# Will this change to a Trainium2 kernel pass its check?

The kernel runs 3 model parts in a row (pe, gru, lumina) on the 8 cores of one Trainium2 chip. It is written with Tile and Bass and kept as a source tree under src/, which a build step joins into one file. The check builds it, runs it in the instruction-level simulator with the race detector on, and compares the outputs with a reference. The source before the change passes.

## The change

~~~diff
--- a/src/common/banks.py
+++ b/src/common/banks.py
@@ -39,6 +39,7 @@
     ("l_score", (0, 1, 2), "l_att", "l_att", ()),
     ("l_max", (3, 4, 6), "l_att", "l_att", ()),
     ("l_out", (3, 4, 5), "l_att", "l_att", ("l_max",)),
+    ("l_turn", (3, 4), "l_att", "l_att", ("l_max", "l_out")),
     ("l_row", (7, 2), "l_att", "l_att", ("l_score",)),
     ("warm_att", (7,), "l_att", "l_att", ("l_row",)),
     ("early", (7,), "l_att", "l_att", ("l_row", "warm_att")),
--- a/src/common/softmax.py
+++ b/src/common/softmax.py
@@ -42,18 +42,9 @@
     k.act.after(*probs_free)
     ring.read[u] = (k.act, k.act.mark(nc.scalar.activation(out=probs, in_=ps, func=ACT.Exp, scale=scale)))
     return ring.read[u][1]
-def value_unit(k, out, values, probs, probs_mark, first, last):
-    k.pe.after(k.act, probs_mark)
-    return k.pe.mark(k.nc.tensor.matmul(out, lhsT=values, rhs=probs, start=first, stop=last))
 def weigh_unit(k, out, values, probs, mark, first, last):
     k.pe.after(k.act, mark)
     for t in range(out.shape[1]):
         inst = k.nc.tensor.matmul(out[:, t], lhsT=probs[:, t * P : (t + 1) * P], rhs=values, start=first and t == 0, stop=last, skip_group_check=True)
     return inst
-def halves(odd):
-    return (slice(64, 128), slice(0, 64)) if odd else (slice(0, 64), slice(64, 128))
-def log(k, out, sums):
-    return k.nc.scalar.activation(out=out, in_=sums, func=ACT.Ln)
-def inverse(k, out, logs):
-    return k.nc.scalar.activation(out=out, in_=logs, func=ACT.Exp, scale=-1.0)
 
--- a/src/lumina/attention.py
+++ b/src/lumina/attention.py
@@ -1,10 +1,11 @@
 from src.common import banks, softmax
 from src.common.names import ACT, AXIS, P
 from src.lumina.config import HEADS, SCALE, TILES, TOKENS
-BANKS_MAX, BANKS_ROW, BANKS_SCORE, BANKS_OUT = (banks.of(n) for n in ("l_max", "l_row", "l_score", "l_out"))
-def run(k, turns, v, beside, idle, spare):
+BANKS_MAX, BANKS_ROW, BANKS_SCORE, BANKS_OUT, BANKS_TURN = (banks.of(n) for n in ("l_max", "l_row", "l_score", "l_out", "l_turn"))
+EACH = 65
+def run(k, turns, v, beside, spare):
     nc, sb = k.nc, k.sb
-    maxima, rows, probs, done = {}, {}, {}, {}
+    maxima, rows, probs, divided = {}, {}, {}, {}
     turns[2].hold(k.pe)
     for h in range(HEADS):
         ps = sb.bank(BANKS_MAX[h])
@@ -35,22 +36,22 @@
     for h in range(HEADS):
         k.pe.after(k.dve, spared if h == HEADS - 1 else maxima[h])
         beside(h)
+        out = sb.bank(BANKS_OUT[h])[:, 0 : TILES * EACH].rearrange("p (t e) -> p t e", e=EACH)
         for t in range(TILES):
-            done[h] = softmax.value_unit(k, sb.bank(BANKS_OUT[h])[:, 0:TOKENS], sb.l_va[:, t, h], sb.l_PT[:, h, t], probs[h], t == 0, t == TILES - 1)
-    idle()
+            inst = softmax.weigh_unit(k, out, sb.l_va[:, t, h, 0:EACH], sb.l_PT[:, h, t], probs[h], t == 0, t == TILES - 1)
+        k.dve.after(k.pe, k.pe.mark(inst))
+        rec = sb.l_rec[:, h]
+        k.dve.chain(nc.vector.reciprocal(rec, out[:, :, 64]))
+        divided[h] = k.dve.mark(nc.vector.tensor_mul(sb.l_mixt[:, :, 64 * h : 64 * h + 64], out[:, :, 0:64], rec.unsqueeze(2).broadcast_to([P, TILES, 64])))
     mixed = {}
-    for group in ((0, 1), (2,)):
-        slot = group[0] // 2
-        for h in group:
-            mine, sums = softmax.halves(h == 1)
-            k.act.after(k.pe, done[h])
-            inst = softmax.log(k, sb.l_lnr[mine, slot], sb.bank(BANKS_OUT[h])[sums, 0:TOKENS])
-        k.act.chain(inst)
-        rows = slice(0, 64 * len(group))
-        k.dve.after(k.act, k.act.mark(softmax.inverse(k, sb.l_rl[rows, slot], sb.l_lnr[rows, slot])))
-        for h in group:
-            mine = softmax.halves(h == 1)[0]
-            k.dve.after(k.pe, done[h])
-            mixed[h] = k.dve.mark(nc.vector.tensor_mul(sb.l_mix[mine, h // 2], sb.bank(BANKS_OUT[h])[mine, 0:TOKENS], sb.l_rl[mine, slot]))
+    for slot, (heads, line, copy) in enumerate((((0, 1), k.act, nc.scalar.copy), ((2,), k.dve, nc.vector.tensor_copy))):
+        rows, cols = slice(0, 64 * len(heads)), slice(64 * heads[0], 64 * heads[-1] + 64)
+        ps = sb.bank_bf(BANKS_TURN[slot])[rows, 0:TOKENS]
+        k.pe.after(k.dve, divided[heads[-1]])
+        for t in range(TILES):
+            inst = nc.tensor.transpose(ps[:, t * P : (t + 1) * P], sb.l_mixt[:, t, cols], sb.k_ident[:, :])
+        line.after(k.pe, k.pe.mark(inst))
+        mark = line.mark(copy(sb.l_mix[rows, slot], ps))
+        mixed |= {h: (line, mark) for h in heads}
     return mixed
 
--- a/src/lumina/enter.py
+++ b/src/lumina/enter.py
@@ -50,6 +50,6 @@
     k.pool.after(k.pool, k.pool.n)
     nc.gpsimd.memset(sb.l_qa[64:128, :, :], 0.0)
     k.pool.chain(nc.gpsimd.memset(sb.l_ka[64:128, :, :], 1.0))
-    k.pool.chain(nc.gpsimd.memset(sb.l_va[:, :, :, :], 1.0))
+    k.pool.chain(nc.gpsimd.memset(sb.l_va[:, :, :, 64:65], 1.0))
     return k.pool.mark(nc.gpsimd.memset(sb.l_w_o[64:128, 1], 0.0))
 
--- a/src/lumina/layer.py
+++ b/src/lumina/layer.py
@@ -20,8 +20,7 @@
     def make(self):
         self.mark = self.turn()
 def weigh_heads(k, turns, v, early, spare):
-    mixed = attention.run(k, turns, v, early.seed, early.make, spare)
-    early.keep()
+    mixed = attention.run(k, turns, v, early.seed, spare)
     output.partials(k, mixed)
     return mixed
 def middle(k, x, idle, fill):
--- a/src/lumina/output.py
+++ b/src/lumina/output.py
@@ -13,7 +13,7 @@
         if m >= 4 and chunk == 0:
             k.pe.after(*spreads[m - 4])
         for h in ((0, 1), (2,))[chunk]:
-            k.pe.after(k.dve, mixed[h])
+            k.pe.after(*mixed[h])
         w = sb.l_w_o[:, chunk, m * P : (m + 1) * P]
         return nc.tensor.matmul(banks_of(m), lhsT=w, rhs=sb.l_mix[:, chunk], start=chunk == 0, stop=chunk == 1)
     for m in range(4):
--- a/src/lumina/plan.py
+++ b/src/lumina/plan.py
@@ -45,10 +45,10 @@
     ("l_t2", V0 + 29184, (P, 3, 256), BF, "l_qkv", "l_qkv"),
     ("l_qa", W_DN + 19456, (P, 3, 256), BF, "gru", "l_att"),
     ("l_ka", W_DN + 20992, (P, 3, 256), BF, "gru", "l_att"),
-    ("l_va", W_DN + 22528, (P, 2, 3, 128), BF, "gru", "l_att"),
+    ("l_va", W_DN + 22528, (P, 2, 3, 66), BF, "gru", "l_att"),
     ("l_PT", V0 + 35328, (P, 3, 2, 256), BF, "l_att", "l_att"),
-    ("l_lnr", V0 + 38400, (P, 2, 256), F32, "l_att", "l_att"),
-    ("l_rl", V0 + 40448, (P, 2, 256), F32, "l_att", "l_att"),
+    ("l_mixt", V0 + 38400, (P, 2, 192), BF, "l_att", "l_att"),
+    ("l_rec", V0 + 40448, (P, 3, 2), F32, "l_att", "l_att"),
     ("l_m2", V0 + 42496, (P, 6), BF, "l_att", "l_att"),
     ("l_mix", V0 + 42528, (P, 2, 256), BF, "l_in", "l_wo"),
     ("l_send", V0 + 43552, (P, 8, 12, 32), BF, "l_wo", "l_down"),
--- a/src/lumina/project.py
+++ b/src/lumina/project.py
@@ -45,10 +45,7 @@
     nc, sb = k.nc, k.sb
     ps = sb.bank(BANKS_V[t])[:, 0:192]
     k.act.after(k.pe, mark)
-    for head in range(3):
-        at = 64 * (head % 2)
-        inst = nc.scalar.copy(sb.l_va[:, t, head, at : at + 64], ps[:, 64 * head : 64 * head + 64])
-    return k.act.mark(inst)
+    return k.act.mark(nc.scalar.copy(sb.l_va[:, t, :, 0:64], ps.rearrange("p (h f) -> p h f", f=64)))
 def turn(k, i, mark):
     return rope.add(k, mark, BANKS[i], TOKENS, k.sb.l_t1[:, i], k.sb.l_t2[:, i], packs(k)[i][1])
 def angled(k, i, normed):
--- a/src/schedule.py
+++ b/src/schedule.py
@@ -45,11 +45,13 @@
         early, shifted, early_rows = gru.Early(k, g), [], []
         k.pe.after(k.pool, blanked)
         mixed = lumina.weigh_heads(k, turns, v, early, lambda: mlp.output_chunk(k, y, 7, seventh.ps, seventh.mark))
-        sixth = mlp.LateChunk(k, 6, banks.of("down_late"), [(k.dve, mixed[2])])
+        sixth = mlp.LateChunk(k, 6, banks.of("down_late"), [mixed[2]])
         def send_early():
             free = (k.act, k.act.n), (k.dve, k.dve.n)
+            early.make()
+            early.keep()
+            sixth.some(8)
             mark = early.rows()
-            sixth.some(16)
             shifted.append(mlp_of_lumina.shift_columns(k, free))
             k.pe.after(*mark)
             early_rows.append(mark)
~~~

## Review

The change replaces the value matmul of attention with a transposed form, and adds a bank entry l_turn and tiles l_mixt and l_rec. First question: how does src/lumina/attention.py order its banks, marks and engines before the change?

~~~text
$ cat -n src/lumina/attention.py | sed -n '1,60p'
1	from src.common import banks, softmax
2	from src.common.names import ACT, AXIS, P
3	from src.lumina.config import HEADS, SCALE, TILES, TOKENS
4	BANKS_MAX, BANKS_ROW, BANKS_SCORE, BANKS_OUT = (banks.of(n) for n in ("l_max", "l_row", "l_score", "l_out"))
5	def run(k, turns, v, beside, idle, spare):
6	    nc, sb = k.nc, k.sb
7	    maxima, rows, probs, done = {}, {}, {}, {}
8	    turns[2].hold(k.pe)
9	    for h in range(HEADS):
10	        ps = sb.bank(BANKS_MAX[h])
11	        for t in range(TILES):
12	            inst = nc.tensor.matmul(ps[:, t * TOKENS : (t + 1) * TOKENS], lhsT=sb.l_qa[:, h, t * P : (t + 1) * P], rhs=sb.l_ka[:, h], start=True, stop=True)
13	        k.dve.after(k.pe, k.pe.mark(inst))
14	        maxima[h] = k.dve.mark(nc.vector.reduce_max(out=sb.l_m2[:, 2 * h : 2 * h + 2], in_=ps.rearrange("p (t n) -> p t n", t=TILES), axis=AXIS.X))
15	    ring = softmax.Pass(BANKS_ROW)
16	    def row(h):
17	        copier = (k.act, k.act, k.dve)[h]
18	        rows[h] = copier, softmax.max_rows(k, sb.l_m2[:, 2 * h : 2 * h + 2], maxima[h], TILES, ring, sb.l_qa[64:65, h], copier)
19	    def score(h):
20	        ps = sb.bank(BANKS_SCORE[h])
21	        k.pe.after(*rows[h])
22	        for t in range(TILES):
23	            inst = nc.tensor.matmul(ps[:, t * TOKENS : (t + 1) * TOKENS], lhsT=sb.l_ka[:, h, t * P : (t + 1) * P], rhs=sb.l_qa[:, h], start=True, stop=True)
24	        k.act.after(k.pe, k.pe.mark(inst))
25	        probs[h] = k.act.mark(nc.scalar.activation(out=sb.l_PT[:, h].rearrange("p t n -> p (t n)"), in_=ps, func=ACT.Exp, scale=SCALE))
26	    k.pe.after(k.act, v)
27	    row(0)
28	    row(1)
29	    score(0)
30	    row(2)
31	    spare()
32	    spared = k.dve.n
33	    score(1)
34	    score(2)
35	    for h in range(HEADS):
36	        k.pe.after(k.dve, spared if h == HEADS - 1 else maxima[h])
37	        beside(h)
38	        for t in range(TILES):
39	            done[h] = softmax.value_unit(k, sb.bank(BANKS_OUT[h])[:, 0:TOKENS], sb.l_va[:, t, h], sb.l_PT[:, h, t], probs[h], t == 0, t == TILES - 1)
40	    idle()
41	    mixed = {}
42	    for group in ((0, 1), (2,)):
43	        slot = group[0] // 2
44	        for h in group:
45	            mine, sums = softmax.halves(h == 1)
46	            k.act.after(k.pe, done[h])
47	            inst = softmax.log(k, sb.l_lnr[mine, slot], sb.bank(BANKS_OUT[h])[sums, 0:TOKENS])
48	        k.act.chain(inst)
49	        rows = slice(0, 64 * len(group))
50	        k.dve.after(k.act, k.act.mark(softmax.inverse(k, sb.l_rl[rows, slot], sb.l_lnr[rows, slot])))
51	        for h in group:
52	            mine = softmax.halves(h == 1)[0]
53	            k.dve.after(k.pe, done[h])
54	            mixed[h] = k.dve.mark(nc.vector.tensor_mul(sb.l_mix[mine, h // 2], sb.bank(BANKS_OUT[h])[mine, 0:TOKENS], sb.l_rl[mine, slot]))
55	    return mixed
~~~

The diff adds l_turn to the bank table. Question: what do the entries of src/common/banks.py mean, and which check do they pass through when l_turn lists l_max and l_out?

~~~text
$ cat -n src/common/banks.py | sed -n '1,80p'
1	from src.common.stages import STAGES
2	ROWS = (
3	    ("tile", (0, 1), "start", "qkv", ()),
4	    ("q", (2,), "start", "qkv", ()),
5	    ("k", (3,), "start", "qkv", ()),
6	    ("pair", (4, 5), "start", "qkv", ()),
7	    ("v", (6,), "start", "qkv", ()),
8	    ("spare", (7,), "start", "qkv", ()),
9	    ("max", (0, 1, 2), "att", "att", ()),
10	    ("max_first", (1, 2, 3, 4), "att", "att", ("max",)),
11	    ("score", (3, 4, 5), "att", "att", ("max_first",)),
12	    ("out", (6, 7), "att", "att", ()),
13	    ("own", (1, 2), "att", "att", ("max", "max_first")),
14	    ("wo0", (0,), "att", "att", ("max",)),
15	    ("norm0", (1, 2), "att", "att", ("max", "max_first", "own")),
16	    ("wo1", (0,), "wo", "wo", ()),
17	    ("norm1", (1, 2), "wo", "wo", ()),
18	    ("up0", (3, 4, 0, 1), "wo", "up", ("wo1", "norm1")),
19	    ("wo2", (5,), "wo", "wo", ()),
20	    ("norm2", (6, 7), "wo", "wo", ()),
21	    ("up", (2, 5, 6, 7), "up", "up", ()),
22	    ("down", (0, 1, 2, 3), "down", "down", ()),
23	    ("rows0", (4, 7), "gru_out", "gru_out", ()),
24	    ("gate_rx", (0, 1), "gru", "gru", ()),
25	    ("gate_z", (2, 3), "gru", "gru", ()),
26	    ("gate_h", (4,), "gru", "gru", ()),
27	    ("state", (5, 6), "down", "gru", ()),
28	    ("warm_gru", (7,), "gru", "gru", ()),
29	    ("shift", (7, 3), "gru", "gru", ("gate_z", "warm_gru")),
30	    ("angles", (1,), "gru", "gru", ("gate_rx",)),
31	    ("late", (1, 3), "gru", "gru_out", ("gate_rx", "gate_z", "shift", "angles")),
32	    ("norm_x", (0, 2), "gru_out", "l_in", ()),
33	    ("rows1_late", (5,), "gru_out", "l_in", ()),
34	    ("down_last", (5,), "l_in", "l_qkv", ("rows1_late",)),
35	    ("warm_in", (3,), "l_in", "l_in", ()),
36	    ("pack", (0, 1, 2), "l_qkv", "l_qkv", ()),
37	    ("mean", (3, 4), "l_qkv", "l_qkv", ()),
38	    ("l_v", (6, 7), "l_qkv", "l_qkv", ()),
39	    ("l_score", (0, 1, 2), "l_att", "l_att", ()),
40	    ("l_max", (3, 4, 6), "l_att", "l_att", ()),
41	    ("l_out", (3, 4, 5), "l_att", "l_att", ("l_max",)),
42	    ("l_row", (7, 2), "l_att", "l_att", ("l_score",)),
43	    ("warm_att", (7,), "l_att", "l_att", ("l_row",)),
44	    ("early", (7,), "l_att", "l_att", ("l_row", "warm_att")),
45	    ("part", (0, 1, 2, 6), "l_wo", "l_wo", ()),
46	    ("sum", (7, 0), "l_wo", "l_wo", ("part",)),
47	    ("rows1_early", (3,), "l_wo", "l_wo", ()),
48	    ("l_norm", (3, 4), "l_wo", "l_wo", ("rows1_early",)),
49	    ("down_late", (5,), "l_wo", "l_wo", ()),
50	    ("shift2", (6,), "l_wo", "l_wo", ("part",)),
51	    ("warm_wo2", (6,), "l_wo", "l_wo", ("part", "shift2")),
52	    ("rows0_late", (7,), "l_wo", "l_wo", ("sum",)),
53	    ("gate", (0, 2, 3, 5), "l_ff", "l_ff", ()),
54	    ("gated", (1, 6, 4, 7), "l_ff", "l_ff", ()),
55	    ("part2", (0, 1, 2, 6), "l_down", "l_down", ()),
56	    ("sum2", (3, 4, 2, 6), "l_down", "l_down", ("part2",)),
57	    ("rows2", (5, 7, 0, 1), "l_down", "l_down", ("part2",)),
58	)
59	def checked(rows):
60	    stage, table = STAGES.index, {}
61	    for i, (name, banks, first, last, _) in enumerate(rows):
62	        for other, others, a, b, _ in rows[:i]:
63	            meet = stage(first) <= stage(b) and stage(a) <= stage(last) and set(banks) & set(others)
64	            assert not meet or other in rows[i][4], (other, name)
65	        table[name] = banks
66	    return table
67	TABLE = checked(ROWS)
68	def of(name):
69	    banks = TABLE[name]
70	    return banks[0] if len(banks) == 1 else banks
~~~

The diff changes l_va and puts l_mixt and l_rec at the old offsets of l_lnr and l_rl. Question: which tiles of src/lumina/plan.py lie near l_va, l_mixt, l_rec and l_mix, and in which spans?

~~~text
$ cat -n src/lumina/plan.py | sed -n '1,75p'
1	from src.common.names import BF, F32, P
2	from src.pe.plan import A0, W_DN
3	W0 = 68608
4	V0 = 4096
5	L0, L1 = A0, A0 + 29184 + 18048
6	ROWS = (
7	    ("l_w_qkv", W0, (P, 12, 576), BF, "down", "l_qkv"),
8	    ("l_w_o", W0 + 13824, (P, 2, 1536), BF, "down", "l_wo"),
9	    ("l_w_mod", W_DN, (P, 12, 1152), BF, "start", "qkv"),
10	    ("l_w_gate", W0 + 47616, (P, 12, 512), BF, "gru", "l_ff"),
11	    ("l_w_up", W0 + 59904, (P, 12, 512), BF, "gru", "l_ff"),
12	    ("l_w_down", W0 + 72192, (P, 4, 1536), BF, "gru", "l_down"),
13	    ("l_silu", 3264, (P, 12), BF, "start", "wo"),
14	    ("l_modown", 3296, (P, 9), F32, "start", "gru"),
15	    ("l_mod", 3360, (P, 8, 9), F32, "start", "end"),
16	    ("l_g1", 3648, (P, 12), F32, "start", "end"),
17	    ("l_g2", 3712, (P, 12), F32, "start", "end"),
18	    ("l_th", 3776, (P, 12), F32, "start", "gru"),
19	    ("l_c0", 3872, (P, 12), F32, "start", "gru"),
20	    ("l_nT", L0 + 25856, (P, 6, 32), BF, "l_in", "l_in"),
21	    ("l_cx", L0 + 26240, (P, 6, 32), F32, "l_in", "l_in"),
22	    ("l_sqx", L0 + 27008, (P, 6, 32), BF, "l_in", "l_in"),
23	    ("l_rx", L0 + 27392, (P, 2, 32), F32, "l_in", "l_in"),
24	    ("l_nall", L0 + 7680, (P, 8, 6, 32), BF, "up", "l_qkv"),
25	    ("l_sh", 3936, (P, 12), BF, "start", "end"),
26	    ("l_brow", W0 + 22272, (P, 576), BF, "gru", "l_qkv"),
27	    ("l_f0", L0 + 5120, (P, 576), F32, "gru", "l_in"),
28	    ("l_f1", L0 + 10752, (P, 576), F32, "gru", "l_in"),
29	    ("l_f2", L0 + 13056, (P, 576), F32, "gru", "l_in"),
30	    ("l_f3", L0 + 15360, (P, 576), F32, "gru", "l_in"),
31	    ("l_f4", L0 + 52480, (P, 576), F32, "gru", "l_in"),
32	    ("l_f5", W0 + 19968, (P, 576), F32, "gru", "l_in"),
33	    ("l_xT", L1, (P, 12, 32), BF, "l_in", "l_wo"),
34	    ("l_angx", W0 + 84480, (P, 8, 2, 32, 2), BF, "gru", "l_in"),
35	    ("l_angn", L0 + 7424, (P, 2, 2, 32), BF, "up", "l_in"),
36	    ("l_cosT", W0 + 86784, (P, 256), BF, "gru", "l_qkv"),
37	    ("l_sinT", W0 + 87296, (P, 256), BF, "gru", "l_qkv"),
38	    ("l_recv", V0, (P, 8, 384), BF, "l_in", "l_down"),
39	    ("l_h2all", V0 + 6144, (P, 8, 12, 32), BF, "l_in", "l_ff"),
40	    ("l_sq", V0 + 18432, (P, 3, 256), BF, "l_qkv", "l_qkv"),
41	    ("l_rs", V0 + 19968, (P, 3, 256), F32, "l_qkv", "l_qkv"),
42	    ("l_ln", V0 + 23040, (P, 3, 256), F32, "l_qkv", "l_qkv"),
43	    ("l_qg", V0 + 26112, (P, 3, 256), BF, "l_qkv", "l_qkv"),
44	    ("l_t1", V0 + 27648, (P, 3, 256), BF, "l_qkv", "l_qkv"),
45	    ("l_t2", V0 + 29184, (P, 3, 256), BF, "l_qkv", "l_qkv"),
46	    ("l_qa", W_DN + 19456, (P, 3, 256), BF, "gru", "l_att"),
47	    ("l_ka", W_DN + 20992, (P, 3, 256), BF, "gru", "l_att"),
48	    ("l_va", W_DN + 22528, (P, 2, 3, 128), BF, "gru", "l_att"),
49	    ("l_PT", V0 + 35328, (P, 3, 2, 256), BF, "l_att", "l_att"),
50	    ("l_lnr", V0 + 38400, (P, 2, 256), F32, "l_att", "l_att"),
51	    ("l_rl", V0 + 40448, (P, 2, 256), F32, "l_att", "l_att"),
52	    ("l_m2", V0 + 42496, (P, 6), BF, "l_att", "l_att"),
53	    ("l_mix", V0 + 42528, (P, 2, 256), BF, "l_in", "l_wo"),
54	    ("l_send", V0 + 43552, (P, 8, 12, 32), BF, "l_wo", "l_down"),
55	    ("l_x2", V0 + 18432, (P, 12, 32), F32, "l_wo", "l_down"),
56	    ("l_x2b", V0 + 19968, (P, 12, 32), BF, "l_wo", "l_wo"),
57	    ("l_c", V0 + 20736, (P, 12, 32), F32, "l_wo", "l_wo"),
58	    ("l_sq2", V0 + 22272, (P, 12, 32), BF, "l_wo", "l_wo"),
59	    ("l_rstd", V0 + 23040, (P, 2, 32), F32, "l_wo", "l_wo"),
60	    ("l_rsall", V0 + 33536, (P, 8, 32), F32, "l_in", "l_ff"),
61	    ("l_u", V0 + 19968, (P, 2, 256), F32, "l_ff", "l_ff"),
62	    ("l_sh2", 1312, (P, 12), BF, "start", "end"),
63	    ("l_bgu", 1280, (P, 8), F32, "start", "end"),
64	    ("l_h2", V0 + 23296, (P, 12, 32), BF, "l_wo", "l_wo"),
65	    ("l_hid", V0 + 24064, (P, 4, 256), BF, "l_ff", "l_down"),
66	    ("l_sg", V0 + 26112, (P, 2, 256), F32, "l_ff", "l_ff"),
67	    ("l_y", V0 + 29696, (P, 12, 32), BF, "l_down", "end"),
68	    ("l_yn", V0 + 30464, (32, 1536), BF, "l_down", "end"),
69	)
~~~

The diff also changes the caller. Question: what surrounds weigh_heads, early and sixth in src/schedule.py?

~~~text
$ cat -n src/schedule.py | sed -n '1,80p'
1	from concourse import mybir
2	from src.common import banks, tables
3	from src.common.results import Rows
4	from src.common.sections import passage
5	from src.common.warm import warm
6	from src.gru import layer as gru
7	from src.gru.output import rows as rows_of
8	from src.lumina import enter, fold, project
9	from src.lumina import layer as lumina
10	from src.lumina import mlp as mlp_of_lumina
11	from src.pe import layer as pe
12	from src.pe import mlp
13	def run(k):
14	    with k.tc.manual_schedule(engines={mybir.EngineType.SP}):
15	        stages(k)
16	def stages(k):
17	    sb = k.sb
18	    y0, y0_last, y1 = Rows(k, "y0", 10, 768), Rows(k, "y0_last", 10, 256), Rows(k, "y1", 6, 768)
19	    y2 = [Rows(k, "y2a", 2, 768), Rows(k, "y2b", 2, 768)]
20	    with passage(k, "all", [row[0] for row in sb.rows], (y0, y1), (y0_last, *y2)):
21	        y, entry, angles = pe.run(k)
22	        angles.spread(k)
23	        ones, folded, y0_rows = enter.blank(k), fold.Fold(k), mlp.RowsOf(k, y, banks.of("rows0"))
24	        weights = lumina.Late(k)
25	        g, late = gru.run(k, entry, weights.beside, folded, angles.make)
26	        x, free = enter.norm_and_send(k, g, late, lambda: y0_rows.turn(range(3)))
27	        weights.behind()
28	        folded.scale()
29	        folded.weights()
30	        last = rows_of(k, sb.l_xT[:, 0:6], (k.dve, x), banks.of("rows1_late"), sb.g_y1[:, 1], k.act)
31	        y0_rows.turn(range(3, 6))
32	        wide, narrow = y0_rows.copy(slice(0, 768))
33	        for line, mark in free:
34	            k.pe.after(line, mark)
35	        project.seed(k, folded, (0,))
36	        seventh = mlp.LateChunk(k, 7, banks.of("down_last"), [(k.act, last)])
37	        seventh.some(20)
38	        k.pe.after(k.act, narrow)
39	        project.seed(k, folded, (1,))
40	        blanked = enter.blank_rows(k)
41	        k.x.arrived(k.pool, "nall")
42	        wide_rows, narrow_rows = (0, sb.pe_y0n[:, 0, 0:768], (k.act, wide)), (8, sb.pe_y0n[0:32, 1, 0:768], (k.act, narrow))
43	        k.x.to_first([y0.pieces(k, wide_rows, narrow_rows), y1.pieces(k, (4, sb.g_y1[0:32, 1], (k.act, last)))])
44	        turns, v = project.run(k, folded, angles.mark, ones, seventh.some)
45	        early, shifted, early_rows = gru.Early(k, g), [], []
46	        k.pe.after(k.pool, blanked)
47	        mixed = lumina.weigh_heads(k, turns, v, early, lambda: mlp.output_chunk(k, y, 7, seventh.ps, seventh.mark))
48	        sixth = mlp.LateChunk(k, 6, banks.of("down_late"), [(k.dve, mixed[2])])
49	        def send_early():
50	            free = (k.act, k.act.n), (k.dve, k.dve.n)
51	            mark = early.rows()
52	            sixth.some(16)
53	            shifted.append(mlp_of_lumina.shift_columns(k, free))
54	            k.pe.after(*mark)
55	            early_rows.append(mark)
56	        def send_rows(part, rows, *ready):
57	            k.x.to_first([y2[part].pieces(k, (0, rows, *ready))])
58	            y2[part].sent(k)
59	        x2 = lumina.middle(k, x, send_early, sixth.some)
60	        mlp.output_chunk(k, y, 6, sixth.ps, sixth.mark)
61	        wide, narrow = mlp.late_rows(k, y, banks.of("rows0_late"))
62	        last_rows = (0, sb.pe_y0n[:, 0, 768:1024], (k.act, wide)), (8, sb.pe_y0n[0:32, 1, 768:1024], (k.act, narrow))
63	        k.x.to_first([y0_last.pieces(k, *last_rows), y1.pieces(k, (0, sb.g_y1[0:64, 0], *early_rows))])
64	        y0_last.sent(k)
65	        warm(k, banks.of("warm_wo2"), 10)
66	        tables.use(k, tables.SILU)
67	        for out in (y0, y1):
68	            out.arrived(k, k.sp)
69	        k.x.arrived(k.sp, "h2b")
70	        mlp_of_lumina.run(k, x2, shifted[0], (k.act, narrow), send_rows)
71	        k.x.departed(k.pool, k.x.so_far())
72	    y0.store(k, k.outs[0], slice(0, 768), (k.nc.sync,) * 2)
73	    y1.store(k, k.outs[1])
74	    with passage(k, "wide", (), (y0_last,)):
75	        y0_last.arrived(k, k.sp)
76	    y0_last.store(k, k.outs[0], slice(768, 1024))
77	    with passage(k, "first", (), y2[:1]):
78	        y2[0].arrived(k, k.sp)
79	    y2[0].store(k, k.outs[2], slice(0, 768))
80	    with passage(k, "last", (), y2[1:]):
~~~

The reads showed that early takes bank 7 in stage l_att, and that sum takes bank 7 in stage l_wo while src/schedule.py line 49 opens send_early. The printed table puts sum on banks 7 and 0 and rows1_early on bank 3. Question: in src/lumina/output.py, where do the partial sums, the exchange and the idle callback stand, and who reads bank 7?

~~~text
$ cat -n src/lumina/output.py | sed -n '1,80p'
1	from src.common import banks, consts, norm
2	from src.common.names import P
3	from src.common.warm import warm
4	from src.lumina import mod, reduce
5	from src.lumina.config import EPS, GATE_A, KC, OWN, PARTS, TOKENS, WIDTH
6	BANKS, BANKS_SUM, BANKS_NORM, BANK_SPARE = (banks.of(n) for n in ("part", "sum", "l_norm", "warm_wo2"))
7	def partials(k, mixed):
8	    nc, sb = k.nc, k.sb
9	    spreads, banks_of = [], lambda m: sb.bank(BANKS[m % 4])[:, 0:TOKENS]
10	    for i in range(2):
11	        k.stream.wait(k.pe, f"l_w_o{i}")
12	    def product(m, chunk):
13	        if m >= 4 and chunk == 0:
14	            k.pe.after(*spreads[m - 4])
15	        for h in ((0, 1), (2,))[chunk]:
16	            k.pe.after(k.dve, mixed[h])
17	        w = sb.l_w_o[:, chunk, m * P : (m + 1) * P]
18	        return nc.tensor.matmul(banks_of(m), lhsT=w, rhs=sb.l_mix[:, chunk], start=chunk == 0, stop=chunk == 1)
19	    for m in range(4):
20	        product(m, 0)
21	    for m in range(KC):
22	        if m >= 4:
23	            product(m, 0)
24	        mark = k.pe.mark(product(m, 1))
25	        spreads.append(reduce.spread(k, m, banks_of(m), mark))
26	        reduce.send(k, "att", spreads, "nall")
27	def finish(k, x_mark, idle, fill):
28	    nc, sb = k.nc, k.sb
29	    idle()
30	    parts = []
31	    k.dve.after(k.dve, x_mark)
32	    for part, chunks in enumerate(PARTS):
33	        x2 = sb.l_x2[:, chunks]
34	        reduce.gated(k, "att", part, BANKS_SUM[part], GATE_A, x2)
35	        rounded = k.dve.mark(nc.vector.tensor_add(sb.l_x2b[:, chunks], x2, sb.l_xT[:, chunks]))
36	        x2_mark = k.dve.mark(nc.vector.tensor_add(x2, x2, sb.l_xT[:, chunks]))
37	        parts += [(sb.l_x2b[:, m], k.dve, rounded) for m in range(chunks.start, chunks.stop)]
38	    total = norm.sums(k, parts, BANKS_NORM[0], OWN)
39	    def gather(part, mark):
40	        chunks = PARTS[part]
41	        k.pool.after(k.dve, mark)
42	        k.x.gather(f"h2{'ab'[part]}", sb.l_h2all[:, :, chunks].rearrange("p r c t -> p r (c t)"), sb.l_h2[:, chunks].rearrange("p c t -> p (c t)"), (k.pool, "att1"))
43	    steps = norm.split_norm(
44	        k, x2_mark, sb.l_x2[:, :, :], total, sb.l_c[:, :, :], sb.l_sq2[:, :, :], sb.l_rstd[:, 1], sb.l_rstd[:, 0], KC, OWN, WIDTH,
45	        consts.eps(k, EPS), BANKS_NORM, sb.l_h2[:, :, :], sb.l_g2[:, :], PARTS, gather,
46	    )
47	    next(steps)
48	    warm(k, BANK_SPARE, 3)
49	    k.pool.after(k.act, norm.finish(steps))
50	    k.x.gather("root", sb.l_rsall[:, :, :], sb.l_rstd[:, 0])
51	    fill()
52	    return x2_mark
~~~

The printed lines of src/schedule.py name gru.Early with rows but do not show the line where it is defined. Question: in which files are Early, LateChunk and their bank lookups written?

~~~text
$ grep -rnE 'class Early|class LateChunk|"early"|rows1_early|def keep|def make|def seed|Early\(|l_lnr|l_rl|l_va|l_mix|softmax\.(log|inverse|halves|value_unit|weigh_unit)' src
src/pe/layer.py:12:        self.early, self.late, self.consts, self.qkv = (Batch(tc, n) for n in ("early", "late", "consts", "qkv"))
src/pe/layer.py:58:    def keep(n, bank, mark):
src/pe/mlp.py:76:class LateChunk:
src/pe/attention.py:73:        inst = softmax.weigh_unit(k, out, sb.pe_va[:, u, h, 0:EACH], probs[:, u, 0:n], s.scored[job, t], u == 0, u == TILES - 1)
src/pe/attention.py:94:def keep(k, s, j):
src/gru/output.py:8:    def seed(self, parts=(0, 1)):
src/gru/layer.py:26:    def seed():
src/gru/layer.py:36:class Early:
src/gru/layer.py:38:        self.k, self.g, self.part = k, g, output.Output(k, 0, 2, (banks.of("early"),))
src/gru/layer.py:39:    def seed(self, i):
src/gru/layer.py:41:    def make(self):
src/gru/layer.py:43:    def keep(self):
src/gru/layer.py:49:        return k.act, output.rows(k, k.sb.g_yT[:, :, :], (k.act, self.kept), banks.of("rows1_early"), k.sb.g_y1[:, 0], k.act)
src/gru/state.py:14:def keep_turned(k, g, s, marks):
src/gru/state.py:45:def keep(k, g, s):
src/schedule.py:45:        early, shifted, early_rows = gru.Early(k, g), [], []
src/common/banks.py:44:    ("early", (7,), "l_att", "l_att", ("l_row", "warm_att")),
src/common/banks.py:47:    ("rows1_early", (3,), "l_wo", "l_wo", ()),
src/common/banks.py:48:    ("l_norm", (3, 4), "l_wo", "l_wo", ("rows1_early",)),
src/lumina/output.py:18:        return nc.tensor.matmul(banks_of(m), lhsT=w, rhs=sb.l_mix[:, chunk], start=chunk == 0, stop=chunk == 1)
src/lumina/layer.py:20:    def make(self):
src/lumina/project.py:12:def seed(k, fold, tiles):
src/lumina/project.py:44:def keep_values(k, t, mark):
src/lumina/project.py:50:        inst = nc.scalar.copy(sb.l_va[:, t, head, at : at + 64], ps[:, 64 * head : 64 * head + 64])
src/lumina/plan.py:48:    ("l_va", W_DN + 22528, (P, 2, 3, 128), BF, "gru", "l_att"),
src/lumina/plan.py:50:    ("l_lnr", V0 + 38400, (P, 2, 256), F32, "l_att", "l_att"),
src/lumina/plan.py:51:    ("l_rl", V0 + 40448, (P, 2, 256), F32, "l_att", "l_att"),
src/lumina/plan.py:53:    ("l_mix", V0 + 42528, (P, 2, 256), BF, "l_in", "l_wo"),
src/lumina/mod.py:27:def keep(k, blocks, bank, mark):
src/lumina/fold.py:30:    def keep_shift(self):
src/lumina/fold.py:46:    def seed(self, out, at, n, turned):
src/lumina/enter.py:46:    return k.pool.mark(k.nc.gpsimd.memset(k.sb.l_mix[64:128, 1], 0.0))
src/lumina/enter.py:53:    k.pool.chain(nc.gpsimd.memset(sb.l_va[:, :, :, :], 1.0))
src/lumina/attention.py:39:            done[h] = softmax.value_unit(k, sb.bank(BANKS_OUT[h])[:, 0:TOKENS], sb.l_va[:, t, h], sb.l_PT[:, h, t], probs[h], t == 0, t == TILES - 1)
src/lumina/attention.py:45:            mine, sums = softmax.halves(h == 1)
src/lumina/attention.py:47:            inst = softmax.log(k, sb.l_lnr[mine, slot], sb.bank(BANKS_OUT[h])[sums, 0:TOKENS])
src/lumina/attention.py:50:        k.dve.after(k.act, k.act.mark(softmax.inverse(k, sb.l_rl[rows, slot], sb.l_lnr[rows, slot])))
src/lumina/attention.py:52:            mine = softmax.halves(h == 1)[0]
src/lumina/attention.py:54:            mixed[h] = k.dve.mark(nc.vector.tensor_mul(sb.l_mix[mine, h // 2], sb.bank(BANKS_OUT[h])[mine, 0:TOKENS], sb.l_rl[mine, slot]))
~~~

The reads showed send_early runs first in finish, after partials, and reduce.gated takes the sum banks 7 and 0 after it; the grep placed Early in src/gru/layer.py. Question: what do Early.seed, make, keep and rows read and write, and on which engines?

~~~text
$ cat -n src/gru/layer.py | sed -n '1,60p'
1	from src.common import banks, tables
2	from src.common.lines import Batch
3	from src.common.warm import warm
4	from src.gru import load, output, state, steps
5	def prefetch(k, between):
6	    up, first = k.up_done, load.input_weights(k)
7	    between = [(key, [(out, in_)]) for key, out, in_ in between]
8	    for items, mark in ((first[:3], k.wo_done), (first[3:], up[0]), (load.recurrent_weights(k), up[3]), (between, up[7]), (load.output_weights(k), up[7])):
9	        for key, parts in items:
10	            k.stream.pieces(key, parts, [(k.pe, mark), (k.pool, k.x2_moved), (k.dve, k.x2_read)])
11	def small_loads(k, free):
12	    batch = Batch(k.tc, "gru_small")
13	    for line, mark in free:
14	        k.pool.after(line, mark)
15	    load.small(k, batch)
16	    return batch
17	class Entry:
18	    def __init__(self, k, small):
19	        self.k, self.g, self.small, self.blank = k, steps.Steps(), small, state.blank(k)
20	    def chunk(self, c, mark):
21	        if c == 0:
22	            state.first(self.k, self.g, self.small, self.blank)
23	        self.last = mark
24	def run(k, entry, start, fold, angles):
25	    g, late = entry.g, output.Output(k, 2, 1, banks.of("late"))
26	    def seed():
27	        k.pe.after(k.act, fold.rows)
28	        warm(k, banks.of("warm_gru"), 2)
29	        late.seed()
30	    def beside(parts):
31	        return lambda: [part() for part in parts]
32	    fills = {3: (fold.scale, fold.scale), 4: (fold.scale, fold.scale), 5: (fold.scale, fold.keep_shift)}
33	    steps.run(k, g, entry.last, {0: start, 4: beside((angles, fold.shift)), 5: seed}, fills)
34	    tables.use(k, tables.ATTENTION)
35	    return g, late
36	class Early:
37	    def __init__(self, k, g):
38	        self.k, self.g, self.part = k, g, output.Output(k, 0, 2, (banks.of("early"),))
39	    def seed(self, i):
40	        self.part.seed((i,))
41	    def make(self):
42	        self.made = self.part.add(self.g, 0)
43	    def keep(self):
44	        k = self.k
45	        k.act.after(k.pe, self.made)
46	        self.kept = k.act.mark(k.nc.scalar.copy(k.sb.g_yT[:, :, :], self.part.banks[0]))
47	    def rows(self):
48	        k = self.k
49	        return k.act, output.rows(k, k.sb.g_yT[:, :, :], (k.act, self.kept), banks.of("rows1_early"), k.sb.g_y1[:, 0], k.act)
~~~

The grep placed the seed step of the Output class at src/gru/output.py line 8. Hazard named: tiles read by the delayed make may be overlaid in stage l_wo. Question: which tiles and waits do Output and rows use?

~~~text
$ cat -n src/gru/output.py | sed -n '1,60p'
1	from src.common.names import P
2	from src.gru.config import FIRST_BLOCK, KC, SEQ
3	PAIR = 2 * SEQ
4	class Output:
5	    def __init__(self, k, first, pairs, banks):
6	        self.k, self.first, self.pairs, self.n, self.each = k, first, pairs, PAIR * pairs, KC // len(banks)
7	        self.banks = [k.sb.bank(bank)[:, 0 : self.each * self.n].rearrange("p (m t) -> p m t", t=self.n) for bank in banks]
8	    def seed(self, parts=(0, 1)):
9	        k, sb, x0 = self.k, self.k.sb, SEQ * FIRST_BLOCK + PAIR * self.first
10	        chunk = [self.banks[m // self.each][:, m % self.each] for m in range(KC)]
11	        for m in range(KC) if 0 in parts else ():
12	            rhs = sb.pe_y0[:, m, x0 : x0 + self.n]
13	            k.nc.tensor.matmul(chunk[m], lhsT=sb.k_ident[:, :], rhs=rhs, start=m % self.each == 0, stop=False, skip_group_check=True)
14	        for m in range(KC) if 1 in parts else ():
15	            lhs = sb.g_b_o[:, m * P : (m + 1) * P]
16	            k.nc.tensor.matmul(chunk[m], lhsT=lhs, rhs=sb.k_ones[0:1, 0 : self.n], start=False, stop=False, skip_group_check=True)
17	        for i in range(8):
18	            k.stream.wait(k.pe, f"g_w_o{i}")
19	    def add(self, g, i):
20	        k, sb = self.k, self.k.sb
21	        last = 2 * (self.first + self.pairs)
22	        for chunks, line, marks in ((range(4), k.act, g.heads), (range(4, KC), k.dve, g.tails)):
23	            k.pe.after(line, marks[last])
24	            for m in range(self.each):
25	                at = (self.each * i + m) * P
26	                for c in chunks:
27	                    lhs = sb.g_w_o[:, c, at : at + P]
28	                    inst = self.product(i, m, lhs, c)
29	        return k.pe.mark(inst)
30	    def product(self, i, m, lhs, c):
31	        at = 64 * self.first + 48
32	        rhs = self.k.sb.g_hT[:, c].rearrange("p s b -> p (s b)")[:, at : at + 64 * self.pairs - 32]
33	        if self.pairs == 2:
34	            rhs = self.k.sb.g_hT[:, c, 1:5].rearrange("p (i s) b -> p i (s b)", i=2)[:, :, 16:48]
35	        return self.k.nc.tensor.matmul(self.banks[i][:, m], lhsT=lhs, rhs=rhs, start=False, stop=c == KC - 1, skip_group_check=True)
36	def rows(k, x, mark, bank, out, line):
37	    n = x.shape[2]
38	    ps = k.sb.bank_bf(bank)[0:n, 0 : KC * P]
39	    k.pe.after(*mark)
40	    for m in range(KC):
41	        inst = k.nc.tensor.transpose(ps[:, m * P : (m + 1) * P], x[:, m], k.sb.k_ident[:, :])
42	    line.after(k.pe, k.pe.mark(inst))
43	    return line.mark((k.nc.scalar.copy if line is k.act else k.nc.vector.tensor_copy)(out[0:n], ps))
~~~

The printed src/lumina/plan.py gives l_send and l_x2 the first stage l_wo. Early.make now waits on g.heads and g.tails after partials. Hazard: g_hT or g_w_o may be overwritten meanwhile. Question: what spans and last stages does src/gru/plan.py give?

~~~text
$ grep -rnE '^    \("|^[A-Z_0-9, ]+ = |STAGES' src/gru/plan.py
3:W0 = 4096
4:G0 = A0 + 29184 + 10240
5:ROWS = (
6:    ("g_w_in", W0, (P, 6, 2304), BF, "down", "gru"),
7:    ("g_w_back", W0 + 27648, (P, 6, 2304), BF, "down", "gru"),
8:    ("g_w_o", W0 + 55296, (P, 6, 768), BF, "down", "l_wo"),
9:    ("g_h", G0, (P, 192), F32, "down", "gru"),
10:    ("g_hs", G0 + 768, (P, 192), F32, "gru", "gru"),
11:    ("g_hb", G0 + 1536, (P, 192), BF, "down", "gru"),
12:    ("g_hT", G0 + 1920, (P, 6, 7, 32), BF, "down", "l_wo"),
13:    ("g_zh", G0 + 4608, (P, 192), F32, "gru", "gru"),
14:    ("g_nu", G0 + 5376, (P, 192), F32, "gru", "gru"),
15:    ("g_zhb", G0 + 6144, (P, 192), BF, "gru", "gru"),
16:    ("g_nub", G0 + 6528, (P, 192), BF, "gru", "gru"),
17:    ("g_b_in", G0 + 6912, (1, 2304), BF, "down", "gru"),
18:    ("g_b_o", G0 + 11520, (1, 768), BF, "down", "l_wo"),
19:    ("g_r", A0 + 25856, (P, 192), F32, "gru", "gru"),
20:    ("g_z", A0 + 26624, (P, 192), F32, "gru", "gru"),
21:    ("g_n", A0 + 27392, (P, 192), F32, "gru", "gru"),
22:    ("g_t", A0 + 28160, (P, 192), F32, "gru", "gru"),
23:    ("g_y1", W_DN + 16384, (P, 2, 768), BF, "gru", "l_wo"),
24:    ("g_yT", A0 + 17664, (P, 6, 64), BF, "gru", "l_wo"),
~~~

Early keeps its sum in bank 7, now across partials. Question: do spread, send and gated in src/lumina/reduce.py touch bank 7, and what do they wait on?

~~~text
$ cat -n src/lumina/reduce.py | sed -n '1,75p'
1	from src.common.names import P
2	from src.lumina import mod
3	from src.lumina.config import OWN, PARTS
4	def count(part):
5	    return PARTS[part].stop - PARTS[part].start
6	def spread(k, m, ps, mark):
7	    dst, src = k.sb.l_send[:, :, m], ps.rearrange("p (s t) -> p s t", t=OWN)
8	    line, copy = ((k.act, k.nc.scalar.copy), (k.dve, k.nc.vector.tensor_copy))[m % 2]
9	    line.after(k.pe, mark)
10	    k.x.departed(line, k.send_free)
11	    return line, line.mark(copy(dst, src))
12	def send(k, key, spreads, behind):
13	    for i, chunks in enumerate(PARTS):
14	        if len(spreads) == chunks.stop:
15	            for line, mark in spreads[-2:]:
16	                k.pool.after(line, mark)
17	            dst = k.sb.l_recv[:, :, :].rearrange("p r (m t) -> p r m t", t=OWN)[:, :, chunks].rearrange("p r m t -> p r (m t)")
18	            k.x.scatter(f"{key}{i}", dst, k.sb.l_send[:, :, chunks].rearrange("p s m t -> p s (m t)"), (k.pool, behind))
19	def total(k, key, part, bank):
20	    k.x.arrived(k.pe, f"{key}{part}")
21	    return sums(k, PARTS[part], bank)
22	def sums(k, chunks, bank):
23	    cols, n = slice(chunks.start * OWN, chunks.stop * OWN), (chunks.stop - chunks.start) * OWN
24	    ps = k.sb.bank(bank)[:, 0:n]
25	    for r in range(8):
26	        inst = k.nc.tensor.matmul(ps, lhsT=k.sb.k_ident[:, :], rhs=k.sb.l_recv[:, r, cols], start=(r == 0), stop=(r == 7))
27	    return ps.rearrange("p (m t) -> p m t", t=OWN), k.pe.mark(inst)
28	def gated(k, key, part, bank, which, out):
29	    sums, mark = total(k, key, part, bank)
30	    gate = mod.vector(k, which, PARTS[part].start, count(part)).unsqueeze(2).broadcast_to([P, count(part), OWN])
31	    k.dve.after(k.pe, mark)
32	    return k.dve.chain(k.nc.vector.tensor_mul(out, sums, gate))
~~~

weigh_unit gives start=True for the first query tile alone, so the second tile of the same bank depends on what start does to the bank. Question: where do the docs define what start does to the bank?

~~~text
$ grep -rnE 'pending|zero_region|zero region|skip_group_check|same.engine|same engine' docs
(library or docs, not printed)
~~~

On trn2, memories/02-psum.md has start=True clear the written bits, not the data, of the 2 KiB bank where the output starts, in the 32-partition quadrants that the matmul writes. The printed grep shows src/pe/attention.py line 73 calls weigh_unit. Question: how does that passing code divide, transpose and wait, compared with the new lumina code?

~~~text
$ cat -n src/pe/attention.py | sed -n '56,115p'
56	    keys = [sb.pe_ka[:, h, u * P : (u + 1) * P] for u in range(t, t + tiles)]
57	    s.scored[job, t] = softmax.score_unit(k, s.score_ring, sb.pe_qa[:, h, t0 : t0 + n], keys, n, SCALE, probs[:, t : t + tiles, 0:n], free)
58	def outputs(k, job):
59	    tiles = CHUNKS[job[0]][3] // P
60	    return k.sb.bank(BANKS_OUT[job[1]])[:, 0 : tiles * EACH].rearrange("p (t e) -> p t e", e=EACH)
61	def hold(k, s, job):
62	    j, h = job
63	    k.pe.after(k.dve, s.divided.get((j - 1, h)))
64	    for pair in s.kept.get(j - 1, ()) if h == 1 else ():
65	        k.pe.after(*pair)
66	def value(k, s, job, t, tiles):
67	    sb, (j, h) = k.sb, job
68	    n = CHUNKS[j][3]
69	    probs, out = (sb.pe_PT0, sb.pe_PT1)[h], outputs(k, job)
70	    if t == 0:
71	        hold(k, s, job)
72	    for u in range(t, t + tiles):
73	        inst = softmax.weigh_unit(k, out, sb.pe_va[:, u, h, 0:EACH], probs[:, u, 0:n], s.scored[job, t], u == 0, u == TILES - 1)
74	    s.weighed[j, h, t + tiles - 1] = k.pe.mark(inst)
75	def divide(k, s, job):
76	    sb, (j, h) = k.sb, job
77	    out = outputs(k, job)
78	    tiles = out.shape[1]
79	    rec = sb.pe_rl[:, h, 0:tiles]
80	    k.dve.after(k.pe, s.weighed[j, h, TILES - 1])
81	    k.dve.after(k.pe, s.turned.get(j - 1))
82	    k.dve.chain(k.nc.vector.reciprocal(rec, out[:, :, 64]))
83	    wide = rec.unsqueeze(2).broadcast_to([P, tiles, 64])
84	    s.divided[job] = k.dve.mark(k.nc.vector.tensor_mul(sb.pe_mixt[:, 0:tiles, 64 * h : 64 * h + 64], out[:, :, 0:64], wide))
85	def turn(k, s, j):
86	    sb, tiles = k.sb, CHUNKS[j][3] // P
87	    k.pe.after(k.dve, s.divided[j, 1])
88	    for t in range(tiles):
89	        inst = k.nc.tensor.transpose(turned(k, j, t), sb.pe_mixt[:, t], sb.k_ident[:, :])
90	    s.turned[j] = k.pe.mark(inst)
91	def turned(k, j, t):
92	    bank, at = (BANKS_OUT[1 - t], 0) if j == LAST else (BANKS_OUT[1], t)
93	    return k.sb.bank_bf(bank)[:, at * P : (at + 1) * P]
94	def keep(k, s, j):
95	    sb, nc, (_, _, _, n, each, own) = k.sb, k.nc, CHUNKS[j]
96	    s.kept[j] = []
97	    parts = ((0, 1, k.act, nc.scalar.copy), (1, 1, k.dve, nc.vector.tensor_copy)) if j == LAST else ((0, n // P, k.dve, nc.vector.tensor_copy),)
98	    for t, tiles, line, copy in parts:
99	        owners = P // each
100	        src = k.sb.bank_bf(BANKS_OUT[1 - t])[:, 0 : tiles * P].rearrange("p (c w) -> p c w", w=each)
101	        line.after(k.pe, s.turned[j])
102	        s.kept[j].append((line, line.mark(copy(sb.pe_mix[:, owners * t : owners * (t + tiles), own : own + each], src))))
103	    for pair in s.kept[j]:
104	        k.pool.after(*pair)
105	    k.x.scatter(f"mix{j}", sb.pe_mixall[:, :, own : own + each], sb.pe_mix[:, :, own : own + each], apart=j == LAST)
106	def begin(k, p, n):
107	    for which in range(2):
108	        p.turns[0, which].hold(k.pe)
109	    k.pe.after(k.pool, p.blank)
110	    k.pe.after(k.act, n.copied[TILES - 1])
111	    return State(k)
112	def run(k, p, s, after_maxes, ahead, behind):
113	    for i in (1, 2):
114	        p.turns[i, 1].hold(k.pe)
115	    for which in range(2):
~~~

reduce.py takes no bank 7 before gated, and the spans of g_hT and g_w_o reach into stage l_wo. The question left is whether the check agrees that the changed kernel keeps each order. How steps.py, the exchange code and the simulator rules behave was not read.

## Verdict

1. The change turns the value product into query-major form, divides on the vector engine, transposes in banks 3 and 4, and delays Early.make and keep past partials.
2. Memory: l_va shrinks at its old offset; l_mixt (768 bytes at V0+38400) ends before l_rec (V0+40448), and l_rec (24 bytes) ends before l_m2 (V0+42496).
3. Banks 3 and 4: the transposes wait for divided[1] and divided[2], after the reads of l_out. rows1_early waits through mixed[0] in partials; l_norm follows mixed[2]. Bank 5 waits for spared, then mixed[2].
4. Bank 7: the early sum stays open through partials, which takes banks 0, 1, 2, 6. rows makes pe wait for kept before gated writes bank 7. g_w_o, g_hT and g_yT live until l_wo.
5. start=True clears the bits of the bank in the quadrants written, and both query tiles write the same partitions, so the second query tile overwrites first and then adds, as pe/attention.py does.
6. reciprocal is chained; both engine marks in mixed are waited for by pe. No cycle was found: each wait is on earlier work.
7. Open with low weight: the exchange code and passage were not read. The bank 7 risk weighs most and comes out ordered.

Forecast: passes.

## The check

~~~text
tile_stack_pe_gru_lumina.py: 47 modules, 2401 lines
Relative error of output 0 in the simulator: 2.944e-03
Relative error of output 1 in the simulator: 4.072e-03
Relative error of output 2 in the simulator: 4.547e-03
1 passed
~~~

## What the pass rests on

The changed kernel passes, and the output does not show why. The candidate is the wait of the tensor engine on divided before the transposes. Question: where do lib and its messages say in what order the last-writer check and the race detector judge a read?

~~~text
$ grep -rnE 'potentially conflicting|RaceCondition|uninitialized' lib/concourse
(library or docs, not printed)
~~~

Question: which docs lines describe the race detector and the check of bytes last written through another tensor?

~~~text
$ grep -rnE 'potentially conflicting|RaceCondition|race detector' docs
(library or docs, not printed)
~~~

The greps pointed to race_detector.pyi lines 41 to 54 for the detector's error types, and to memories/02-psum.md line 206, where two engines' unordered accesses to one PSUM bank and quadrant count as a conflict. Neither showed which check speaks first. Question: does the kernel fail without the one wait before the transposes, and by which check?

The wait of the tensor engine on divided of the last head of each group guards two things in src/lumina/attention.py: the transposes read l_mixt after the vector engine wrote it, and they overwrite banks 3 and 4 after the vector engine read the l_out sums there. Without it the tensor engine goes from the last weigh_unit straight to the transposes, so it should read columns of l_mixt that the vector engine has not yet written, and it also touches bank 3 unordered with the division. Each is an error on its own.

~~~diff
--- a/src/lumina/attention.py
+++ b/src/lumina/attention.py
@@ -47,7 +47,6 @@
     for slot, (heads, line, copy) in enumerate((((0, 1), k.act, nc.scalar.copy), ((2,), k.dve, nc.vector.tensor_copy))):
         rows, cols = slice(0, 64 * len(heads)), slice(64 * heads[0], 64 * heads[-1] + 64)
         ps = sb.bank_bf(BANKS_TURN[slot])[rows, 0:TOKENS]
-        k.pe.after(k.dve, divided[heads[-1]])
         for t in range(TILES):
             inst = nc.tensor.transpose(ps[:, t * P : (t + 1) * P], sb.l_mixt[:, t, cols], sb.k_ident[:, :])
         line.after(k.pe, k.pe.mark(inst))
~~~

The check should fail on the transposes of l_mixt: a RaceCondition between the tensor and vector engines.

~~~text
tile_stack_pe_gru_lumina.py: 47 modules, 2400 lines
E   concourse.bass_interp.WorkerRaceCondition: Worker process crashed during simulation: 1 (exit code 1), 2 (exit code 1), 3 (exit code 1), 4 (exit code 1), 5 (exit code 1), 6 (exit code 1), 7 (exit code 1), 8 (exit code 1)
E   Worker 1 raised bass_rust.RaceCondition: Single-core race (core 0)
E   READ(timed_kernel/l_mixt_218) without proper synchronization with prior op WRITE(timed_kernel/l_mixt_218) which is DVE instruction #251, but this READ is only synchronized with DVE instructions through #249.
E   Prior Instruction I-5177 : DVE TensorTensor wait:S[line_dve]>=210 out=[dt.bfloat16@timed_kernel/l_mixt_218_set:[[384, 128], [192, 2], [1, 64]]] in=[dt.float32@psum_banks_set+1536:[[4096, 128], [65, 2], [1, 64]], dt.float32@timed_kernel/l_rec_219_set:[[6, 128], [1, 2], [0, 64]]] op=AluOpType.mult  update:S[line_dve]++1 layer=timed_kernel
E   Current Instruction I-5203 :  PE Matmult out=[dt.bfloat16@psum_banks_set+3072:[[8192, 128], [1, 128]]] in=[dt.bfloat16@timed_kernel/k_mats_94_set:[[512, 128], [1, 128]], dt.bfloat16@timed_kernel/l_mixt_218_set:[[384, 128], [1, 128]]] start_tensor_calc=True stop_tensor_calc=True is_transpose=True tile_size=(128, 128) tile_position=(0, 0)  layer=timed_kernel
E   Prior WRITE AP: PhysicalAccessPattern(ap=[[384, 128], [192, 2], [1, 64]], offset=0, dtype=dt.bfloat16, dynamic_ap_info=None, memref='timed_kernel/l_mixt_218', memsetref='timed_kernel/l_mixt_218_set', shape_register=None, bass_ap=None)
E   Current READ AP: PhysicalAccessPattern(ap=[[384, 128], [1, 128]], offset=0, dtype=dt.bfloat16, dynamic_ap_info=None, memref='timed_kernel/l_mixt_218', memsetref='timed_kernel/l_mixt_218_set', shape_register=None, bass_ap=None)
E   Shadow view of prior WRITE:2396
E   Shadow view of current READ:1097
E   Prior Instruction Traceback:
E     File "test_sim_stack_pe_gru_lumina.py", line 1161, in test_tile_stack_pe_gru_lumina
E       _rtest()
E     File "test_sim_stack_pe_gru_lumina.py", line 867, in test_tile_stack_pe_gru_lumina
E       _ret = tile_stack_pe_gru_lumina_kernel(tc, ins, outs)
E     File "src/main.py:35, in tile_stack_pe_gru_lumina_kernel
E       schedule__run(k)
E     File "src/schedule.py:15, in schedule__run
E       schedule__stages(k)
E     File "src/schedule.py:47, in schedule__stages
E       mixed = lumina_layer__weigh_heads(k, turns, v, early, lambda: pe_mlp__output_chunk(k, y, 7, seventh.ps, seventh.mark))
E     File "src/lumina/layer.py:23, in lumina_layer__weigh_heads
E       mixed = lumina_attention__run(k, turns, v, early.seed, spare)
E     File "src/lumina/attention.py:45, in lumina_attention__run
E       divided[h] = k.dve.mark(nc.vector.tensor_mul(sb.l_mixt[:, :, 64 * h : 64 * h + 64], out[:, :, 0:64], rec.unsqueeze(2).broadcast_to([common_names__P, lumina_config__TILES, 64])))
E   Current Instruction Traceback:
E     File "test_sim_stack_pe_gru_lumina.py", line 1161, in test_tile_stack_pe_gru_lumina
E       _rtest()
E     File "test_sim_stack_pe_gru_lumina.py", line 867, in test_tile_stack_pe_gru_lumina
E       _ret = tile_stack_pe_gru_lumina_kernel(tc, ins, outs)
E     File "src/main.py:35, in tile_stack_pe_gru_lumina_kernel
E       schedule__run(k)
E     File "src/schedule.py:15, in schedule__run
E       schedule__stages(k)
E     File "src/schedule.py:47, in schedule__stages
E       mixed = lumina_layer__weigh_heads(k, turns, v, early, lambda: pe_mlp__output_chunk(k, y, 7, seventh.ps, seventh.mark))
E     File "src/lumina/layer.py:23, in lumina_layer__weigh_heads
E       mixed = lumina_attention__run(k, turns, v, early.seed, spare)
E     File "src/lumina/attention.py:51, in lumina_attention__run
E       inst = nc.tensor.transpose(ps[:, t * common_names__P : (t + 1) * common_names__P], sb.l_mixt[:, t, cols], sb.k_ident[:, :])
E   caused by RuntimeError: in instruction I-5203: OpDebugInfo(OpDebugInfoData { op_name: None, tensorizer_id: None, filename: Some("tile_stack_pe_gru_lumina.py"), lineno: Some(1090), bass_funcname: Some("lumina_attention__run"), kernel_name: Some("test_tile_stack_pe_gru_lumina:timed_kernel"), 
E   (The other workers' errors are in this exception's `raised`, and on stderr.)
1 failed
~~~

## Why

In src/lumina/attention.py the vector engine writes l_mixt with tensor_mul, and before each group's transposes the tensor engine waits for divided of that group's last head. With that line removed, the run ended in a RaceCondition on l_mixt: a transpose into bank 3 read it while synchronized with DVE instructions through #249 only, and head 0's write was #251. The same line also orders the reuse of banks 3 and 4 after the division's reads; the runs do not isolate that, nor the delayed Early.make on bank 7.

In the source before the change and in the version that passed, the tensor engine read the heads' divided results (l_mix, and in the new form l_mixt too) behind a wait for the engine that wrote them; the run without the wait between l_mixt's writes and its transposes failed.

Read before the verdict: src/lumina/attention.py:1-60, src/common/banks.py:1-80, src/lumina/plan.py:1-75, src/schedule.py:1-80, src/lumina/output.py:1-80, src/gru/layer.py:1-60, src/gru/output.py:1-60, src/lumina/reduce.py:1-75, src/pe/attention.py:56-115.
